# Will this change to a Trainium2 kernel pass its check?

The kernel runs 3 model parts in a row (ditl, santa, persimmon) on the 8 cores of one Trainium2 chip. It is written with Tile and Bass and kept as a source tree under src/, which a build step joins into one file. The check builds it, runs it in the instruction-level simulator with the race detector on, and compares the outputs with a reference. The source before the change passes.

## The change

~~~diff
--- a/src/common/loom.py
+++ b/src/common/loom.py
@@ -1,18 +1,31 @@
-from collections import deque
+from dataclasses import dataclass
 WARM_FROM = 2.0
+@dataclass
+class Entry:
+    scope: str
+    work: object
+    after: tuple
 class Loom:
     def __init__(self, nc, warm):
-        self.nc, self.warm, self.backlog, self.reached, self.clock = nc, warm, deque(), {}, 0.0
+        self.nc, self.warm, self.backlog, self.reached, self.clock = nc, warm, [], {}, 0.0
         self.last_copy = None
-    def later(self, scope, work):
-        self.backlog.append((scope, work))
-    def _piece(self):
-        scope, work = self.backlog[0]
-        with self.nc.named_scope(scope):
-            item = next(work, None)
+    def later(self, scope, work, after=(), low=False):
+        entry = Entry(scope, work, after)
+        at = len(self.backlog) if low else sum(not e.low for e in self.backlog)
+        entry.low = low
+        self.backlog.insert(at, entry)
+    def _due(self, entry):
+        mark, us = entry.after or (None, 0)
+        return mark is None or mark in self.reached and self.clock >= self.reached[mark] + us
+    def _piece(self, force=False):
+        entry = next((e for e in self.backlog if self._due(e)), self.backlog[0] if force and self.backlog else None)
+        if entry is None:
+            return None
+        with self.nc.named_scope(entry.scope):
+            item = next(entry.work, None)
         if item is None:
-            self.backlog.popleft()
-            self.reached[scope] = self.clock
+            self.backlog.remove(entry)
+            self.reached[entry.scope] = self.clock
             return 0.0
         if isinstance(item, str):
             self.reached[item] = self.clock
@@ -20,22 +33,27 @@
         self.clock += item
         return item
     def space(self, us):
-        while us > 0 and self.backlog:
-            us -= self._piece()
+        while us > 0 and (piece := self._piece()) is not None:
+            us -= piece
         return us
     def fill(self, us):
         us = self.space(us)
+        if us > 0:
+            self.clock += us
         if us > WARM_FROM:
             self.warm(us - WARM_FROM / 2)
-            self.clock += us
-    def run(self, work, gap):
+    def spend(self, us):
+        self.clock += us
+    def run(self, work, gap, own=False):
         for item in work:
             if item == 0:
                 self.fill(gap)
+            elif own:
+                self.spend(item)
     def until(self, mark):
         while mark not in self.reached:
             assert self.backlog, f"nothing in the backlog reaches {mark}"
-            self._piece()
+            self._piece(force=True)
     def wait(self, mark, us):
         self.until(mark)
         self.fill(us - (self.clock - self.reached[mark]))
--- a/src/program.py
+++ b/src/program.py
@@ -13,8 +13,8 @@
         self.env, arena = env, env.arena
         self.pool = stack.enter_context(env.tc.tile_pool(name="small", bufs=1))
         banks = {
-            "s1": (0, 1, 2), "s2": (3, 4, 5), "work": (4, 5), "pv": (6,), "wide": (0, 1, 2, 3), "chain": (7,),
-            "late": (4, 5, 6, 7), "values": (6, 7), "early": (5,),
+            "s1": (0, 1, 2), "s2": (3, 4, 5), "work": (4, 5), "pv": (6,), "wide": (0, 1, 2), "chain": (7,),
+            "late": (4, 5, 6, 7), "values": (6, 7), "early": (5,), "own": (6, 3),
         }
         self.roles = {name: Banks(arena, firsts, name) for name, firsts in banks.items()}
         self.scratch = {
--- a/src/santa/run.py
+++ b/src/santa/run.py
@@ -1,3 +1,5 @@
+from itertools import chain
+from src.common.loom import braid
 from src.ditl import mlp as d_mlp
 from src.ditl.config import GROUPS as D_GROUPS
 from src.persimmon import attend as p_attend
@@ -38,23 +40,23 @@
             env.stream.wait_for(arrived)
             s_load.weight(env, "w_up")
             p_load.keys(env)
+            loom.reached["s.loads"] = loom.clock
         loom.later("s.attn", s_attend.attend(env, roles, p.pool, p.scratch["s"], load_rest))
-        for c in range(SEQS // CHUNK):
-            loom.later("p.keys", p_attend.flip_keys(env, roles["work"], c))
-        loom.later("s.up_bias", fold.up_bias(env, roles["work"], p.s_columns))
-    if name == "a":
+        p.flips = chain.from_iterable(p_attend.flip_keys(env, roles["work"], c) for c in range(SEQS // CHUNK))
+        loom.later("s.up_bias", fold.up_bias(env, roles["work"], p.s_columns), after=("s.attn", 0), low=True)
         loom.wait("s.attn.a", 7)
+        loom.later("s.o.b", s_out.project_out(env, roles["own"], p.s["b"]), after=("s.attn.b", 7))
     else:
         loom.until("s.o.b")
+        loom.until("s.up_bias")
 def output(p, name):
     env, loom, banks, g = p.env, p.env.loom, p.roles["chain"], p.s[name]
     if name == "a":
-        loom.run(s_out.project_out(env, banks, g), 0.5)
+        loom.run(s_out.project_out(env, banks, g), 0.5, own=True)
     else:
         loom.later("s.up.a", s_mlp.up(env, p.roles["wide"], p.plain, p.s["a"]))
     s_out.spread(env, banks, p.pool, p.s_columns, g)
     if name == "a":
-        loom.later("s.o.b", s_out.project_out(env, p.roles["work"], p.s["b"]))
         loom.until("s.o.b")
         return
     probe = env.nc.gpsimd.tensor_copy(env.take("s_probe")[:], env["s_h_b"][:1, 0, 0, :1])
@@ -65,7 +67,7 @@
 def up(p, name):
     env, loom, late = p.env, p.env.loom, p.roles["late"]
     if name == "a":
-        loom.later("s.up.b", s_mlp.up(env, p.roles["wide"], p.line, p.s["b"]))
+        loom.later("s.up.b", braid(s_mlp.up(env, p.roles["wide"], p.line, p.s["b"]), p.flips))
         env.fill(1)
         for i in range(2):
             d_mlp.write(env, late, D_GROUPS[i], i)
~~~

## Review

The change rewrites Loom as a prioritised list, imports braid from src/common/loom.py, takes bank 3 out of wide, adds an own role on banks 6 and 3 and braids p.flips into s.up.b. How does src/santa/run.py order the queued works and the marks around lines 29 to 72?

~~~text
$ cat -n src/santa/run.py | sed -n '1,80p'
1	from src.ditl import mlp as d_mlp
2	from src.ditl.config import GROUPS as D_GROUPS
3	from src.persimmon import attend as p_attend
4	from src.persimmon import load as p_load
5	from src.persimmon import out as p_out
6	from src.persimmon import rows as p_rows
7	from src.persimmon.config import CHUNK, SEQS
8	from src.program import EXP_AND_LN
9	from src.santa import attend as s_attend
10	from src.santa import fold, project
11	from src.santa import load as s_load
12	from src.santa import mlp as s_mlp
13	from src.santa import out as s_out
14	from src.santa.config import DOWN_ORDER
15	def enter(p, name):
16	    env, loom, work, pool, s = p.env, p.env.loom, p.roles["chain"], p.pool, p.s[name]
17	    if name == "a":
18	        for tile in ("s_k", "s_v", "s_q", "s_xf"):
19	            env.take(tile)
20	        env.nc.gpsimd.memset(env["s_v"][:, :, 128:129], 1.0)
21	    d_mlp.finish(env, work, pool, p.d[name])
22	    env.fill(0.5)
23	    project.spread(env, work, pool, s)
24	    project.residual(env, p.s_columns, s)
25	    if name == "a":
26	        project.bias_diagonals(env)
27	    project.keys_and_values(env, work, s)
28	    if name == "b":
29	        loom.until("d.down.c")
30	        d_mlp.finish(env, work, pool, p.d["c"])
31	    else:
32	        loom.later("s.q.a", project.queries(env, p.roles["wide"], s))
33	def attention(p, name):
34	    env, loom, roles = p.env, p.env.loom, p.roles
35	    if name == "a":
36	        env.nc.scalar.preload_act_table_set(EXP_AND_LN)
37	        def load_rest(arrived):
38	            env.stream.wait_for(arrived)
39	            s_load.weight(env, "w_up")
40	            p_load.keys(env)
41	        loom.later("s.attn", s_attend.attend(env, roles, p.pool, p.scratch["s"], load_rest))
42	        for c in range(SEQS // CHUNK):
43	            loom.later("p.keys", p_attend.flip_keys(env, roles["work"], c))
44	        loom.later("s.up_bias", fold.up_bias(env, roles["work"], p.s_columns))
45	    if name == "a":
46	        loom.wait("s.attn.a", 7)
47	    else:
48	        loom.until("s.o.b")
49	def output(p, name):
50	    env, loom, banks, g = p.env, p.env.loom, p.roles["chain"], p.s[name]
51	    if name == "a":
52	        loom.run(s_out.project_out(env, banks, g), 0.5)
53	    else:
54	        loom.later("s.up.a", s_mlp.up(env, p.roles["wide"], p.plain, p.s["a"]))
55	    s_out.spread(env, banks, p.pool, p.s_columns, g)
56	    if name == "a":
57	        loom.later("s.o.b", s_out.project_out(env, p.roles["work"], p.s["b"]))
58	        loom.until("s.o.b")
59	        return
60	    probe = env.nc.gpsimd.tensor_copy(env.take("s_probe")[:], env["s_h_b"][:1, 0, 0, :1])
61	    env.stream.wait_for(probe.ins.name)
62	    s_load.weight(env, "w_down")
63	    p_load.weights(env)
64	    p_load.tables(env)
65	def up(p, name):
66	    env, loom, late = p.env, p.env.loom, p.roles["late"]
67	    if name == "a":
68	        loom.later("s.up.b", s_mlp.up(env, p.roles["wide"], p.line, p.s["b"]))
69	        env.fill(1)
70	        for i in range(2):
71	            d_mlp.write(env, late, D_GROUPS[i], i)
72	            loom.space(8)
73	    else:
74	        loom.space(12)
75	        d_mlp.write(env, late, D_GROUPS[2], 2)
76	    loom.until(f"s.up.{name}")
77	    if name == "b":
78	        p_load.output_weights(env)
79	def first_down(p):
80	    env, loom, wide, work = p.env, p.env.loom, p.roles["wide"], p.roles["late"]
~~~

The change imports braid from src/common/loom.py. How does braid interleave its two generators, and how do the unchanged methods take pieces from the backlog?

~~~text
$ cat -n src/common/loom.py | sed -n '1,60p'
1	from collections import deque
2	WARM_FROM = 2.0
3	class Loom:
4	    def __init__(self, nc, warm):
5	        self.nc, self.warm, self.backlog, self.reached, self.clock = nc, warm, deque(), {}, 0.0
6	        self.last_copy = None
7	    def later(self, scope, work):
8	        self.backlog.append((scope, work))
9	    def _piece(self):
10	        scope, work = self.backlog[0]
11	        with self.nc.named_scope(scope):
12	            item = next(work, None)
13	        if item is None:
14	            self.backlog.popleft()
15	            self.reached[scope] = self.clock
16	            return 0.0
17	        if isinstance(item, str):
18	            self.reached[item] = self.clock
19	            return 0.0
20	        self.clock += item
21	        return item
22	    def space(self, us):
23	        while us > 0 and self.backlog:
24	            us -= self._piece()
25	        return us
26	    def fill(self, us):
27	        us = self.space(us)
28	        if us > WARM_FROM:
29	            self.warm(us - WARM_FROM / 2)
30	            self.clock += us
31	    def run(self, work, gap):
32	        for item in work:
33	            if item == 0:
34	                self.fill(gap)
35	    def until(self, mark):
36	        while mark not in self.reached:
37	            assert self.backlog, f"nothing in the backlog reaches {mark}"
38	            self._piece()
39	    def wait(self, mark, us):
40	        self.until(mark)
41	        self.fill(us - (self.clock - self.reached[mark]))
42	def braid(main, side, every=1):
43	    for i, item in enumerate(main):
44	        yield item
45	        if i % every == every - 1:
46	            extra = next(side, None)
47	            if extra is not None:
48	                yield extra
49	    yield from side
~~~

The lines showed that src/program.py builds roles with Banks, and that braid ends by draining its side. How do Banks and Slots take memory, and what makes a stray?

~~~text
$ cat -n src/common/arena.py | sed -n '1,80p'
1	from dataclasses import dataclass
2	from concourse import bass, mybir
3	SBUF_BYTES = 200 * 1024
4	BANK_BYTES = 2048
5	BANKS = 8
6	ALIGN = 32
7	@dataclass(frozen=True)
8	class Region:
9	    name: str
10	    shape: tuple
11	    dtype: object
12	    first: str
13	    last: str
14	    at: int
15	    @property
16	    def bytes(self):
17	        n = mybir.dt.size(self.dtype)
18	        for extent in self.shape[1:]:
19	            n *= extent
20	        return -(-n // ALIGN) * ALIGN
21	def check_plan(regions, stages):
22	    when, placed = {s: i for i, s in enumerate(stages)}, []
23	    for r in regions:
24	        lo, hi, end = when[r.first], when[r.last], r.at + r.bytes
25	        assert lo <= hi and end <= SBUF_BYTES, r
26	        for other, a, b, x, y in placed:
27	            assert other != r.name and not (a < end and r.at < b and x <= hi and lo <= y), f"{r.name} meets {other}"
28	        placed.append((r.name, r.at, end, lo, hi))
29	class Arena:
30	    def __init__(self, tc, stack, regions, stages):
31	        self.regions = {r.name: r for r in regions}
32	        check_plan(regions, stages)
33	        self.when, self.now = {s: i for i, s in enumerate(stages)}, 0
34	        self.strays = set()
35	        self.sbuf = stack.enter_context(tc.tile_pool(name="arena", bufs=1))
36	        self.psum = stack.enter_context(tc.tile_pool(name="banks", bufs=1, space=bass.MemoryType.PSUM))
37	    def enter(self, stage):
38	        assert self.when[stage] >= self.now, f"{stage} comes too late"
39	        self.now = self.when[stage]
40	    def check(self, name):
41	        r = self.regions[name]
42	        if not self.when[r.first] <= self.now <= self.when[r.last]:
43	            stage = next(s for s, i in self.when.items() if i == self.now)
44	            self.strays.add(f"{name} lives {r.first}..{r.last}, used in {stage}")
45	    def take(self, name):
46	        self.check(name)
47	        r = self.regions[name]
48	        return self.sbuf.tile(list(r.shape), r.dtype, name=name, offset=r.at)
49	    def bank(self, first, shape, dtype, name):
50	        return self.psum.tile(shape, dtype, name=name, offset=first * BANK_BYTES)
51	class Banks:
52	    def __init__(self, arena, firsts, name):
53	        self.arena, self.firsts, self.name, self.turn = arena, firsts, name, 0
54	    def next(self, shape, dtype=mybir.dt.float32):
55	        first = self.firsts[self.turn % len(self.firsts)]
56	        self.turn += 1
57	        return self.arena.bank(first, shape, dtype, self.name)
58	class Slots:
59	    def __init__(self, arena, names):
60	        self.arena, self.names, self.turn = arena, names, 0
61	    def next(self, shape=None, dtype=None):
62	        r = self.arena.regions[self.names[self.turn % len(self.names)]]
63	        self.arena.check(r.name)
64	        self.turn += 1
65	        return self.arena.sbuf.tile(list(shape or r.shape), dtype or r.dtype, name=r.name, offset=r.at)
~~~

The lines of src/santa/run.py showed flip_keys moved from before s.up_bias to a side of s.up.b. What does flip_keys read and write in src/persimmon/attend.py, and does it yield anything with zero or a mark?

~~~text
$ cat -n src/persimmon/attend.py | sed -n '1,70p'
1	from concourse import mybir
2	from src.common.env import ACT, ALU, BF16, F32
3	from src.common.geometry import P
4	from src.common.linear import cost
5	from src.persimmon.config import BLOCKS, CHUNK, FRAME, SCALE, SEQS
6	X = mybir.AxisListType.X
7	def flip_keys(env, banks, c):
8	    nc, rows, half = env.nc, env[f"p_keys{c}"], CHUNK // 2
9	    cols = env.take(f"p_keys{c}")
10	    halves = [banks.next([P, half, BLOCKS, P], BF16) for _ in range(2)]
11	    for b in range(CHUNK):
12	        for block in range(BLOCKS):
13	            nc.tensor.transpose(halves[b // half][:, b % half, block, :], rows[:, b, block, :], env["ident"][:])
14	    nc.vector.tensor_copy(cols[:, :half, :, :], halves[0][:])
15	    nc.scalar.copy(cols[:, half:, :, :], halves[1][:])
16	    yield cost(CHUNK * BLOCKS, P)
17	def pairs_of_q(env, banks):
18	    nc, out, v_cols = env.nc, env["p_q_pairs"], env.take("p_v_cols")
19	    for block in range(BLOCKS):
20	        at = slice(block * P, (block + 1) * P)
21	        ps = banks.next([P, 2, SEQS], BF16)
22	        nc.tensor.transpose(ps[:, 0, :], env["p_qk"][:, 0, at], env["ident"][:SEQS, :SEQS])
23	        nc.tensor.transpose(ps[:, 1, :], env["p_v_rows"][:, at], env["ident"][:SEQS, :SEQS])
24	        for h in range(2):
25	            rows = slice(64 * h, 64 * h + 64)
26	            nc.vector.tensor_copy(out[rows, block, h, :SEQS], ps[rows, 0, :])
27	        nc.vector.tensor_copy(v_cols[:, block, :], ps[:, 1, :])
28	def scores(env, banks, pool):
29	    nc, q, out = env.nc, env["p_q_pairs"], env["p_s_cols"]
30	    ps = banks.next([P, BLOCKS, 2, FRAME])
31	    for b in range(SEQS):
32	        for block in range(BLOCKS):
33	            keys = env[f"p_keys{b // CHUNK}"][:, b % CHUNK, block, :]
34	            nc.tensor.matmul(ps[:, block, :, b], lhsT=keys, rhs=q[:, block, :, b], start=True, stop=True)
35	    env.fill(0.4)
36	    nc.vector.tensor_copy(out[:, :, :, :SEQS], ps[:, :, :, :SEQS])
37	    prod = pool.tile([SEQS, 4, 64], F32, name="p_prod")
38	    qkv = env["p_qk"]
39	    nc.vector.tensor_mul(prod[:].rearrange("f h e -> f (h e)"), qkv[:, 0, :], qkv[:, 1, :])
40	    rows = pool.tile([SEQS, 4], F32, name="p_new_rows")
41	    nc.vector.tensor_reduce(rows[:], prod[:], axis=X, op=ALU.add)
42	    new = env["p_s_new"]
43	    for h in range(2):
44	        nc.vector.tensor_copy(new[64 * h : 64 * h + SEQS, :], rows[:].rearrange("f (c h) -> f h c", h=2)[:, h, :])
45	def softmax(env, banks, pool):
46	    nc, new = env.nc, env["p_s_new"]
47	    w_rows, w_cols = env.take("p_w_rows"), env.take("p_w_cols")
48	    ps = banks.next([P, BLOCKS, P])
49	    for block in range(BLOCKS):
50	        nc.tensor.transpose(ps[:, block, :], env["p_s_cols"][:, block, :, :].rearrange("s h f -> s (h f)"), env["ident_f32"][:])
51	    env.fill(0.6)
52	    top = pool.tile([P, BLOCKS], F32, name="p_top")
53	    nc.vector.tensor_reduce(top[:], ps[:], axis=X, op=ALU.max)
54	    nc.vector.tensor_max(top[:], top[:], new[:])
55	    nc.vector.tensor_scalar(top[:], top[:], -SCALE, None, ALU.mult)
56	    total = pool.tile([P, BLOCKS], F32, name="p_total")
57	    w_new = pool.tile([P, BLOCKS], F32, name="p_w_new")
58	    for block in range(BLOCKS):
59	        bias = top[:, block : block + 1]
60	        nc.scalar.activation(w_rows[:, block, :], ps[:, block, :], ACT.Exp, bias=bias, scale=SCALE, accum_out=total[:, block : block + 1])
61	        nc.scalar.activation(w_new[:, block : block + 1], new[:, block : block + 1], ACT.Exp, bias=bias, scale=SCALE)
62	    nc.vector.tensor_add(total[:], total[:], w_new[:])
63	    nc.vector.reciprocal(total[:], total[:])
64	    nc.vector.tensor_mul(w_new[:], w_new[:], total[:])
65	    for block in range(BLOCKS):
66	        nc.vector.tensor_scalar(w_rows[:, block, :], w_rows[:, block, :], total[:, block : block + 1], None, ALU.mult)
67	    env.fill(4)
68	    back = banks.next([P, BLOCKS, P], BF16)
69	    for block in range(BLOCKS):
70	        nc.tensor.transpose(back[:, block, :], w_rows[:, block, :], env["ident"][:])
~~~

The lines of src/common/arena.py showed that arena.check covers takes by the first and last stage of each region. Which places of memory have which stages in src/santa/plan.py, for the tiles that the change may use at a new time?

~~~text
$ cat -n src/santa/plan.py | sed -n '1,80p'
1	from src.common.arena import Region
2	from src.common.env import BF16, F32
3	from src.common.geometry import P
4	TABLE = (
5	    ("s_rows", (P, 128), BF16, "d.mod", "d.down.a", 180352),
6	    ("s_cols", (P, 108), F32, "d.down.a", "s.out.b", 185248),
7	    ("s_vec_bf", (P, 108), BF16, "d.down.a", "s.out.a", 157344),
8	    ("s_w_in", (P, 16, 4, 128), BF16, "d.mod", "d.down.a", 96768),
9	    ("s_w_one", (P, 8, 4, 128), BF16, "d.down.a", "s.attn.a", 113152),
10	    ("s_bias", (P, 4), F32, "d.down.a", "s.attn.a", 163968),
11	    ("s_up_bias", (P, 8), F32, "s.out.a", "s.up.b", 73344),
12	    ("s_w_o0", (P, 16, 1024), BF16, "d.attn.a", "s.out.a", 0),
13	    ("s_w_o1", (P, 16, 1024), BF16, "d.out.c", "s.out.a", 32768),
14	    ("s_w_up", (P, 16, 1024), BF16, "s.attn.a", "s.up.b", 121344),
15	    ("s_w_down", (P, 8, 2048), BF16, "s.out.b", "p.out", 0),
16	    ("s_k", (P, 768), BF16, "d.fin.a", "s.out.a", 164000),
17	    ("s_v", (P, 6, 130), BF16, "d.fin.a", "s.out.a", 199264),
18	    ("s_q", (P, 2, 768), BF16, "d.fin.a", "s.out.a", 178848),
19	    ("s_xf", (P, 16, 96), F32, "d.fin.a", "s.down.2", 77312),
20	    ("s_y", (P, 16, 96), BF16, "s.down.5", "s.down.2", 111104),
21	    ("s_kv_own_a", (48, 2, 128), BF16, "d.fin.a", "d.fin.b", 138016),
22	    ("s_kv_in_a", (P, 3, 2, 128), BF16, "d.out.c", "s.attn.a", 83968),
23	    ("s_n1_a", (P, 8, 48), BF16, "d.fin.a", "d.down.b", 98816),
24	    ("s_h1_a", (P, 8, 8, 48), BF16, "d.out.c", "s.attn.a", 157568),
25	    ("s_mixed_a", (48, 8, 256), BF16, "d.fin.b", "s.out.a", 66304),
26	    ("s_xr_a", (P, 16, 48), BF16, "s.out.a", "s.out.a", 157568),
27	    ("s_ht_a", (P, 16, 48), BF16, "s.out.a", "s.attn.b", 102400),
28	    ("s_h_a", (P, 8, 16, 48), BF16, "d.fin.b", "s.up.a", 88576),
29	    ("s_hid_a", (P, 8, 384), BF16, "s.out.b", "p.out", 38400),
30	    ("s_yrows0", (48, 2048), BF16, "p.attn", "s.down.2", 32768),
31	    ("s_kv_own_b", (48, 2, 128), BF16, "d.fin.b", "s.out.a", 72704),
32	    ("s_kv_in_b", (P, 3, 2, 128), BF16, "d.fin.a", "s.attn.a", 111616),
33	    ("s_n1_b", (P, 8, 48), BF16, "d.fin.b", "s.out.a", 71936),
34	    ("s_h1_b", (P, 8, 8, 48), BF16, "d.fin.a", "s.attn.a", 105472),
35	    ("s_mixed_b", (48, 8, 256), BF16, "d.fin.b", "s.out.a", 165536),
36	    ("s_xr_b", (P, 16, 48), BF16, "s.out.a", "s.out.b", 100864),
37	    ("s_ht_b", (P, 16, 48), BF16, "s.out.b", "s.up.b", 36864),
38	    ("s_h_b", (P, 8, 16, 48), BF16, "s.out.a", "s.up.b", 105472),
39	    ("s_hid_b", (P, 8, 384), BF16, "s.up.b", "p.qkv", 88576),
40	    ("s_yrows2", (16, 2048), BF16, "s.down.2", "end", 0),
41	    ("s_yrows1", (48, 2048), BF16, "s.down.2", "end", 4096),
42	    ("s_part_0", (P, 8, 16, 16), BF16, "s.down.5", "p.out", 107008),
43	    ("s_part_1", (P, 8, 16, 16), BF16, "s.down.5", "s.down.2", 102912),
44	    ("s_mrow0", (P, 3, 256), BF16, "d.fin.b", "s.up.a", 191840),
45	    ("s_mrow1", (P, 3, 256), BF16, "d.fin.b", "s.up.a", 193376),
46	    ("s_kv_bias", (P, 2, 128), BF16, "d.fin.a", "d.fin.b", 138528),
47	    ("s_mt", (P, 16, 48), BF16, "s.out.a", "s.out.a", 159104),
48	    ("s_parts_0", (P, 8, 16, 16), BF16, "s.up.b", "p.attn", 94720),
49	    ("s_parts_1", (P, 8, 16, 16), BF16, "p.qkv", "s.down.2", 44544),
50	    ("s_parts_2", (P, 8, 16, 16), BF16, "p.attn", "s.down.2", 69248),
51	    ("s_parts_3", (P, 8, 16, 16), BF16, "s.up.b", "p.qkv", 191840),
52	    ("s_parts_4", (P, 8, 16, 16), BF16, "s.up.b", "p.qkv", 69248),
53	    ("s_parts_5", (P, 8, 16, 16), BF16, "s.up.b", "s.down.5", 44544),
54	    ("s_every_3", (P, 3, 2048), BF16, "p.qkv", "p.out", 48768),
55	    ("s_every_0", (P, 2, 2048), BF16, "p.attn", "end", 121088),
56	    ("s_every_2", (P, 1, 2048), BF16, "p.attn", "end", 98816),
57	    ("s_folding", (P, 512), F32, "d.down.a", "d.down.a", 80384),
58	    ("s_probe", (1, 1), BF16, "s.out.b", "s.out.b", 44544),
59	    ("s_w0", (P, 6, 384), BF16, "d.fin.b", "s.attn.b", 174240),
60	    ("s_w1", (P, 6, 384), BF16, "d.fin.b", "s.attn.b", 169632),
61	    ("s_diag0", (P, 3, 128), BF16, "d.fin.b", "s.attn.b", 70400),
62	    ("s_diag1", (P, 3, 128), BF16, "d.fin.b", "s.attn.b", 71168),
63	)
64	def regions():
65	    return [Region(*row) for row in TABLE]
~~~

Those reads showed overlaps to weigh: work (4, 5) lies inside late, and wide loses a bank. Does d_mlp.write keep a bank live across a fill?

~~~text
$ cat -n src/ditl/mlp.py | sed -n '1,80p'
1	from src.common import exchange
2	from src.common.env import ACT
3	from src.common.flip import columns_to_rows
4	from src.common.geometry import CORES, OWN, P
5	from src.common.linear import add_blocks, features_by_tokens
6	from src.ditl import modulation
7	from src.ditl.config import K, M, OUT_GROUPS
8	def up(env, banks, line, g):
9	    env.take(f"d_hid_{g.name}")
10	    hid, w = lambda: env[f"d_hid_{g.name}"], lambda: env["d_w_up"]
11	    whole = next(x for x in OUT_GROUPS.values() if g.tiles[0] in x.tiles)
12	    at = OWN * (g.tiles[0] - whole.tiles[0])
13	    h = lambda: env[f"d_h_{whole.name}"]
14	    for m in range(M):
15	        ps, bias = banks.next([P, g.cols]), env["d_bias"]
16	        def evacuate():
17	            return env.nc.scalar.activation(hid()[:, m, :], ps[:], ACT.Gelu_apprx_tanh, bias=bias[:, 3 + m : 4 + m])
18	        pair = lambda k: (w()[:, k, m * P : (m + 1) * P], h()[:, :, k, at : at + g.own])
19	        yield from line.product(ps, K, pair, g.cols, [w(), h()], [hid(), bias], "scalar", evacuate)
20	def down(env, banks, g):
21	    env.take(f"d_part_{g.name}")
22	    weight, act = lambda k, m: env["d_w_down"][:, k, m * P : (m + 1) * P], lambda k: env[f"d_hid_{g.name}"][:, k, :]
23	    def evacuate(m, ps):
24	        copy = env.nc.scalar.copy if m % 2 else env.nc.vector.tensor_copy
25	        copy(env[f"d_part_{g.name}"][:, :, m, :], ps[:].rearrange("p (r t) -> p r t", r=CORES))
26	    yield from features_by_tokens(env, banks, weight, M, range(K), act, g.cols, evacuate)
27	    exchange.scatter_columns(env, f"d_parts_{g.name}", env[f"d_part_{g.name}"][:])
28	def finish(env, banks, pool, g):
29	    n, x, y = g.own, env["d_xf"][:, :, g.mine], env.take(f"d_y_{g.name}")
30	    ps = add_blocks(env, banks, f"d_parts_{g.name}", K * n)
31	    env.fill(0.5)
32	    modulation.add_gated(env, y[:], x, ps[:].rearrange("p (k t) -> p k t", k=K), n, 5)
33	def write(env, banks, g, i):
34	    n, y = len(g.tiles), env[f"d_y_{g.name}"]
35	    rows, every = env.take(f"d_yrows{i % 2}")[: g.own, :], f"d_every{i}"
36	    ps = columns_to_rows(env, banks, lambda c: y[:, c, :], g.own, K)
37	    env.fill(0.5)
38	    env.nc.scalar.copy(rows, ps[:])
39	    exchange.gather(env, every, rows, "R (j i) n -> S (R i) j n", j=n)
40	    out = env.outs[0][g.first : g.first + g.cols, :].rearrange("(j p) n -> p j n", p=P)
41	    env.nc.gpsimd.dma_start(out=out, in_=env[every][:])
~~~

The change showed fold.up_bias made low and due after s.attn, with the later stage s.attn.b forcing it. Which tiles and banks does fold.up_bias take and read?

~~~text
$ cat -n src/santa/fold.py | sed -n '1,70p'
1	from src.common.env import ACT, ALU
2	from src.common.geometry import P
3	from src.common.linear import cost
4	from src.santa.config import HALF, K, M
5	def vectors(env):
6	    env.nc.vector.tensor_copy(env.take("s_vec_bf")[:], env["s_cols"][:])
7	def _through(env, banks, out, weight, m_tiles, columns, name, biases):
8	    first = columns.at[name][0]
9	    for m in range(m_tiles):
10	        ps = banks.next([P, 1])
11	        for k in range(K):
12	            rhs = env["s_vec_bf"][:, first + k : first + k + 1]
13	            env.nc.tensor.matmul(ps[:], lhsT=weight(k, m), rhs=rhs, start=k == 0, stop=k == K - 1)
14	        env.nc.vector.tensor_add(out()[:, m : m + 1], ps[:], biases()[:, m : m + 1])
15	        yield cost(K, 1)
16	def input_bias(env, banks, columns):
17	    first = columns.at["santa_b_q"][0]
18	    columns.flip(env, banks)
19	    vectors(env)
20	    env.take("s_bias")
21	    weight = lambda k, m: env["s_w_in"][:, k, m, :]
22	    yield from _through(env, banks, lambda: env["s_bias"], weight, 4, columns, "santa_b_a", lambda: env["s_cols"][:, first : first + 4])
23	def input_weights(env, columns):
24	    nc, gain = env.nc, columns.of(env, "santa_g_a")
25	    env.take("s_w_one")
26	    for k in range(HALF):
27	        w, one = env["s_w_in"], env["s_w_one"]
28	        flat = lambda tile, i: tile[:, i, :, :].rearrange("p m c -> p (m c)")
29	        t = env.take("s_folding")
30	        nc.scalar.activation(t[:], flat(w, k + HALF), ACT.Copy, scale=gain[:, k + HALF : k + HALF + 1])
31	        nc.vector.scalar_tensor_tensor(flat(one, k), flat(w, k), gain[:, k : k + 1], t[:], ALU.mult, ALU.add)
32	        yield 0.1
33	def up_bias(env, banks, columns):
34	    env.take("s_up_bias")
35	    weight = lambda k, m: env["s_w_up"][:, k, m * P : (m + 1) * P]
36	    yield from _through(env, banks, lambda: env["s_up_bias"], weight, M, columns, "santa_b_m", lambda: columns.of(env, "santa_b_up"))
~~~

Those lines showed that s_vec_bf ends at s.out.a, and that fold.up_bias reads it per piece; each d_mlp.write takes late before a fill. How long are the pieces that cost and accumulating yield in src/common/linear.py?

~~~text
$ cat -n src/common/linear.py | sed -n '1,80p'
1	from src.common import exchange
2	from src.common.geometry import CORES, P
3	COLUMN = 1 / 1950
4	LEAST = 0.026
5	GRAIN = 0.5
6	def cost(matmuls, columns):
7	    return matmuls * max(LEAST, columns * COLUMN + 0.002)
8	def accumulate(env, ps, pairs):
9	    for _ in accumulating(env, ps, len(pairs), lambda i: pairs[i], 0):
10	        pass
11	def accumulating(env, ps, n, pair, columns):
12	    traced = 0.0
13	    for i in range(n):
14	        lhsT, rhs = pair(i)
15	        env.nc.tensor.matmul(ps, lhsT=lhsT, rhs=rhs, start=i == 0, stop=i == n - 1)
16	        traced += cost(1, columns)
17	        if traced >= GRAIN and i < n - 1:
18	            yield traced
19	            traced = 0.0
20	    yield traced
21	def features_by_tokens(env, banks, weight, k_tiles, m_tiles, act, cols, evacuate):
22	    for m in m_tiles:
23	        ps = banks.next([P, cols])
24	        yield from accumulating(env, ps[:], k_tiles, lambda k: (weight(k, m), act(k)), cols)
25	        evacuate(m, ps)
26	def few_tokens(env, banks, weight, k_tiles, m_tiles, act, n, arrivals=None):
27	    ps = banks.next([P, m_tiles, n])
28	    for m in range(m_tiles):
29	        for k in range(k_tiles):
30	            product = env.nc.tensor.matmul(ps[:, m, :], lhsT=weight(k, m), rhs=act(k), start=k == 0, stop=k == k_tiles - 1)
31	            if arrivals:
32	                exchange.read(env, arrivals, product)
33	    return ps
34	def add_blocks(env, banks, name, n):
35	    ps, recv = banks.next([P, n]), env[name][:].rearrange("p r k t -> p r (k t)")
36	    for r in range(CORES):
37	        product = env.nc.tensor.matmul(ps[:], lhsT=env["ident"][:], rhs=recv[:, r, :], start=r == 0, stop=r == CORES - 1)
38	        exchange.read(env, name, product)
39	    return ps
~~~

The lines of src/santa/run.py showed s_mlp.up queued with p.plain for group a and p.line for group b. What do Line and Plain yield?

~~~text
$ grep -rnE . src/common/line.py
1:from src.common.linear import accumulating, cost
2:RING = 4
3:class Line:
4:    def __init__(self, env, name):
5:        self.env, self.name, self.turn = env, name, 0
6:        self.filled = [env.tc.alloc_semaphore(f"{name}_filled{i}") for i in range(RING)]
7:        self.emptied = {e: [env.tc.alloc_semaphore(f"{name}_{e}{i}") for i in range(RING)] for e in ("scalar", "vector")}
8:    def product(self, ps, n, pair, columns, reads, writes, engine, evacuate):
9:        env = self.env
10:        filled, emptied = self.filled[self.turn % RING], self.emptied[engine][self.turn % RING]
11:        self.turn += 1
12:        done = {(filled, 1): [ps[:], *(t[:] for t in reads)], (emptied, 1): [ps[:], *(t[:] for t in writes)]}
13:        with env.tc.tile_critical(name=self.name, done=done) as self.section:
14:            for i in range(n):
15:                lhsT, rhs = pair(i)
16:                last = env.nc.tensor.matmul(ps[:], lhsT=lhsT, rhs=rhs, start=i == 0, stop=i == n - 1)
17:            last.then_inc(filled, 1)
18:            getattr(env.nc, engine).wait_ge(filled, 1)
19:            evacuate().then_inc(emptied, 1)
20:        yield cost(n, columns)
21:class Plain:
22:    def __init__(self, env):
23:        self.env = env
24:    def product(self, ps, n, pair, columns, reads, writes, engine, evacuate):
25:        yield from accumulating(self.env, ps[:], n, pair, columns)
26:        evacuate()
~~~

The linear and plan lines price up_bias at 8 pieces of 16 times 0.026, which is 3.328, below the 7 set for s.o.b; Line cycles RING = 4 semaphores against three wide banks. Which lines draw from late, work, wide and the other roles?

~~~text
$ grep -rnE 'roles\[|"late"|p\.flips|p\.folded|RING|\.line\b|wide|late\b|HOLD' src
src/ditl/run.py:20:    env, work = p.env, p.roles["work"]
src/ditl/run.py:34:    env, work, wide, pool = p.env, p.roles["work"], p.roles["wide"], p.pool
src/ditl/run.py:37:    p.columns_of_x, p.own_x = d_first.columns(env, wide, pool), d_first.own_columns(env, (p.roles["pv"], p.roles["chain"]))
src/ditl/run.py:48:def modulate(p):
src/ditl/run.py:49:    env, work, wide, pool, columns = p.env, p.roles["work"], p.roles["wide"], p.pool, p.d_columns
src/ditl/run.py:79:        loom.later("d.up.a", d_mlp.up(env, p.roles["wide"], p.plain, p.d["a"]))
src/ditl/run.py:81:    env, work, g = p.env, p.roles["chain" if name == "a" else "late"], OUT_GROUPS[name]
src/ditl/run.py:93:    env, loom, wide, work, s_cols = p.env, p.env.loom, p.roles["wide"], p.roles["work"], p.s_columns
src/ditl/run.py:95:    p.folded = chain(fold.input_bias(env, work, s_cols), fold.input_weights(env, s_cols))
src/ditl/run.py:96:    loom.later("d.down.a", braid(d_mlp.down(env, wide, p.d["a"]), p.folded, 2))
src/ditl/run.py:97:    loom.later("d.up.b", d_mlp.up(env, wide, p.plain, p.d["b"]))
src/ditl/run.py:98:    loom.later("d.down.b", d_mlp.down(env, wide, p.d["b"]))
src/ditl/run.py:100:        loom.later(f"d.up.{name}", d_mlp.up(env, wide, p.line, p.d[name]))
src/ditl/run.py:101:        loom.later(f"d.down.{name}", d_mlp.down(env, wide, p.d[name]))
src/ditl/attend.py:4:from src.common.linear import accumulate, cost, features_by_tokens
src/ditl/attend.py:34:        accumulate(env, ps[:, j % 4, :], [*pairs, (env["ones"][:], env["d_v_bias"][:])])
src/ditl/attend.py:54:    shift, units = attention.row_shift(env, roles["s2"]), []
src/ditl/attend.py:58:    fillers = [(("shift", 0), queries_or_keys(env, roles["early"], GROUPS[1], 0, False)), (("third", 0), values(env, roles["values"]))]
src/schedule.py:24:    yield "d.mod", lambda: ditl.modulate(p)
src/schedule.py:44:    env.loom = Loom(env.nc, warmer(env, program.roles["pv"]))
src/common/pace.py:44:        late = deadline[0] == "third" and self.at["second"][0] > deadline[1]
src/common/pace.py:46:        if filler and late and not (first and ahead["first"] < DRY):
src/common/line.py:2:RING = 4
src/common/line.py:6:        self.filled = [env.tc.alloc_semaphore(f"{name}_filled{i}") for i in range(RING)]
src/common/line.py:7:        self.emptied = {e: [env.tc.alloc_semaphore(f"{name}_{e}{i}") for i in range(RING)] for e in ("scalar", "vector")}
src/common/line.py:10:        filled, emptied = self.filled[self.turn % RING], self.emptied[engine][self.turn % RING]
src/common/arena.py:38:        assert self.when[stage] >= self.now, f"{stage} comes too late"
src/common/linear.py:8:def accumulate(env, ps, pairs):
src/common/attention.py:85:        "first": lambda u: maxima(env, cfg, roles["s1"], pool, u), "shift": lambda u: _shift(env, slots, u),
src/common/attention.py:86:        "third": lambda u: blend(env, cfg, roles["pv"], pool, u.w, u), "second": lambda u: weights(env, cfg, roles["s2"], u.w, u),
src/santa/project.py:4:from src.common.linear import accumulate, features_by_tokens
src/santa/project.py:23:    accumulate(env, ps[:].rearrange("t m c -> t (m c)"), [*pairs, (env["ones"][:, : g.own], flat)])
src/santa/run.py:16:    env, loom, work, pool, s = p.env, p.env.loom, p.roles["chain"], p.pool, p.s[name]
src/santa/run.py:32:        loom.later("s.q.a", project.queries(env, p.roles["wide"], s))
src/santa/run.py:43:            loom.later("p.keys", p_attend.flip_keys(env, roles["work"], c))
src/santa/run.py:44:        loom.later("s.up_bias", fold.up_bias(env, roles["work"], p.s_columns))
src/santa/run.py:50:    env, loom, banks, g = p.env, p.env.loom, p.roles["chain"], p.s[name]
src/santa/run.py:54:        loom.later("s.up.a", s_mlp.up(env, p.roles["wide"], p.plain, p.s["a"]))
src/santa/run.py:57:        loom.later("s.o.b", s_out.project_out(env, p.roles["work"], p.s["b"]))
src/santa/run.py:66:    env, loom, late = p.env, p.env.loom, p.roles["late"]
(56 lines in all)
~~~

The lines showed that up(b) holds a late bank over env.fill(0.5), where the fourth flip can draw banks 4 and 5. Line 81 of src/ditl/run.py gives late to group bc: how many late banks does src/ditl/out.py draw?

~~~text
$ cat -n src/ditl/out.py | sed -n '1,60p'
1	from src.common import exchange
2	from src.common.attention import turn_rows
3	from src.common.geometry import P
4	from src.common.linear import few_tokens
5	from src.common.norm import column_norm
6	from src.ditl import modulation
7	from src.ditl.config import EPS, GROUPS, K
8	def project_out(env, banks, pool, g, arrived=lambda name: None):
9	    n, w, x = g.own, env["d_w_o"], env["d_xf"][:, :, g.mine]
10	    mixed, rounded, at = env.take(f"d_mt{'w' * (n > 48)}")[:, :, :n], env.take(f"d_xr_{g.name}"), 0
11	    for part in (p for p in GROUPS if set(p.tiles) <= set(g.tiles)):
12	        rows = env[f"d_mixed_{part.name}"]
13	        env.loom.run(turn_rows(env, banks, mixed[:, :, at : at + part.own], f"d_mixed_{part.name}", rows, part.own), 0.3)
14	        at += part.own
15	    arrived(env.loom.last_copy)
16	    env.fill(0.4)
17	    each = K if n * K <= 512 else K // 2
18	    for m in range(0, K, each):
19	        ps = few_tokens(env, banks, lambda k, i: w[:, k, (m + i) * P : (m + i + 1) * P], K, each, lambda k: mixed[:, k, :], n)
20	        env.fill(1.2 if m + each == K else 0)
21	        modulation.add_gated(env, x[:, m : m + each, :], x[:, m : m + each, :], ps[:], n, 2, m)
22	        env.nc.scalar.copy(rounded[:, m : m + each, :], x[:, m : m + each, :])
23	def spread(env, banks, pool, columns, g):
24	    own = env.take(f"d_ht_{g.name}")
25	    column_norm(env, banks, pool, own[:], env["d_xf"][:, :, g.mine], env[f"d_xr_{g.name}"], K, g.own, EPS, True, env["d_gain"][:, K:])
26	    exchange.gather_columns(env, f"d_h_{g.name}", own[:])
27	    return modulation.add_gated_bias(env, pool, env["d_xf"][:, :, g.mine], g.own, 5, columns.of(env, "ditl_b_down"))
~~~

Line 13 of src/ditl/out.py draws late in turn_rows for each part, few_tokens once or twice by n * K against 512, and column_norm draws from it too. What K, groups and shape of d_mixed fix that count, and does src/ditl/run.py draw late elsewhere?

~~~text
$ grep -rnE '^[A-Z_]+ = |Group\(|d_out\.|"late"|\bwork\b.*(p\.d|g\b)|"d_mixed_|"d_yrows|"d_every|"d_y_|def output' src/ditl
src/ditl/first.py:6:ON_ACT = (1,)
src/ditl/config.py:3:WIDTH = 1024
src/ditl/config.py:4:K = WIDTH // 128
src/ditl/config.py:5:TOKENS = 1024
src/ditl/config.py:6:TILES = TOKENS // 128
src/ditl/config.py:7:MINE = TOKENS // 8
src/ditl/config.py:8:HIDDEN = 4096 // 8
src/ditl/config.py:9:M = HIDDEN // 128
src/ditl/config.py:10:HEADS = 2
src/ditl/config.py:11:HEAD = 64
src/ditl/config.py:12:EPS = 1e-6
src/ditl/config.py:13:GROUPS = (Group((0, 1, 2), "a"), Group((3, 4, 5), "b"), Group((6, 7), "c"))
src/ditl/config.py:14:OUT_GROUPS = {"a": GROUPS[0], "bc": Group((3, 4, 5, 6, 7), "bc")}
src/ditl/config.py:15:ATTENTION = Shape(width=HEAD, scale=0.125, causal=False, keys=TOKENS)
src/ditl/config.py:16:COLUMNS = (("ditl_b_q", 1), ("ditl_b_k", 1), ("ditl_b_v", 1), ("ditl_b_up", 4), ("ditl_b_o", 8), ("ditl_b_down", 8))
src/ditl/config.py:17:SHARDS = {
src/ditl/mlp.py:29:    n, x, y = g.own, env["d_xf"][:, :, g.mine], env.take(f"d_y_{g.name}")
src/ditl/mlp.py:34:    n, y = len(g.tiles), env[f"d_y_{g.name}"]
src/ditl/mlp.py:35:    rows, every = env.take(f"d_yrows{i % 2}")[: g.own, :], f"d_every{i}"
src/ditl/plan.py:4:TABLE = (
src/ditl/plan.py:39:    ("d_mixed_a", (48, 8, 128), BF16, "start", "d.out.a", 74688),
src/ditl/plan.py:46:    ("d_y_a", (P, 8, 48), BF16, "d.fin.a", "s.up.a", 195168),
src/ditl/plan.py:48:    ("d_mixed_b", (48, 8, 128), BF16, "start", "d.out.c", 154080),
src/ditl/plan.py:52:    ("d_y_b", (P, 8, 48), BF16, "d.fin.b", "s.up.a", 65536),
src/ditl/plan.py:57:    ("d_mixed_c", (32, 8, 128), BF16, "start", "d.out.c", 182176),
src/ditl/plan.py:61:    ("d_y_c", (P, 8, 32), BF16, "d.fin.b", "s.up.b", 104960),
src/ditl/plan.py:62:    ("d_yrows0", (48, 1024), BF16, "s.up.a", "s.up.b", 102912),
src/ditl/plan.py:63:    ("d_yrows1", (48, 1024), BF16, "s.up.a", "s.up.a", 44544),
src/ditl/plan.py:64:    ("d_every0", (P, 3, 1024), BF16, "s.out.b", "s.up.b", 48768),
src/ditl/plan.py:65:    ("d_every1", (P, 3, 1024), BF16, "s.out.b", "s.up.b", 54912),
src/ditl/plan.py:66:    ("d_every2", (P, 2, 1024), BF16, "s.out.b", "s.down.5", 32768),
src/ditl/run.py:49:    env, work, wide, pool, columns = p.env, p.roles["work"], p.roles["wide"], p.pool, p.d_columns
src/ditl/run.py:61:        for _ in d_attend.queries_or_keys(env, work, g, m, m == 1):
src/ditl/run.py:80:def output(p, name):
src/ditl/run.py:81:    env, work, g = p.env, p.roles["chain" if name == "a" else "late"], OUT_GROUPS[name]
src/ditl/run.py:85:    d_out.project_out(env, work, p.pool, g, load_rest if name == "bc" else lambda name: None)
src/ditl/run.py:89:    d_out.spread(env, work, p.pool, p.d_columns, g)
src/ditl/attend.py:6:ROWS = (slice(0, HEAD), slice(HEAD, 2 * HEAD))
src/ditl/attend.py:7:OTHERS = (slice(HEAD, P), slice(0, HEAD))
src/ditl/attend.py:8:SHIFT = (slice(HEAD, HEAD + 1), slice(0, 1))
(43 lines in all)
~~~

Those lines give six late draws for bc: two turns, two few_tokens as 80 times 8 exceeds 512, two norms; writes 0, 1, 2 then land on banks 6, 7, 4, if unread run.py lines add none. Open: lines 82 to 84 and 86 to 88 of src/ditl/run.py and the library code of tile_critical were not read. Does the check report a cycle around bank 4?

## Verdict

1. The change moves flip_keys from before s.up_bias into s.up.b through braid. Before, output("a") ran until s.o.b, so the flips were finished before up() wrote through late.
2. src/santa/run.py 74: space(12) costs 3 * (16 * 0.198923 + 12 * 0.067641) = 11.983, below 12, so a fourth product runs and the next piece is the fourth flip.
3. d_mlp.write (mlp.py 36-38) draws a late bank for columns_to_rows, calls env.fill(0.5), then reads the bank on scalar. That fill runs the flip, which draws work banks 4 and 5.
4. Late draws: output("bc") makes 2 turns, 2 few_tokens (80 * 8 above 512) and 2 norms, so 6; the three writes get indices 6, 7, 8, which are banks 6, 7, 4. Lines 82-84 and 86-88 of src/ditl/run.py were not read.
5. The flip's transposes likely wait for the write's scalar.copy to release bank 4. That copy follows the flip's scalar.copy, which waits for those transposes: a cycle.
6. s_vec_bf: up_bias needs 3.328, below 7, so it ends in s.out.a.
7. Three wide banks with RING 4: semaphore clearing was not read, so it stays open with less weight.

Forecast: deadlock.

## The check

~~~text
tile_stack_ditl_santa_persimmon.py: 45 modules, 1991 lines
E   concourse.bass_interp.DeadlockException: Deadlock detected!
E   Tile work_4016 (needed by I-4023, InstMatmult from src/persimmon/attend.py:13) is waiting for a slot of tag 'offset=8192 bytes=2048 bufs=1 align_bytes=32' of pool 'banks' (bufs=1); all of that tag's slots are held by late_4004.
E   Tile p_keys3_4014 (needed by I-4029, InstTensorCopy from src/persimmon/attend.py:14) is waiting for a slot of tag 'offset=185696 bytes=3072 bufs=1 align_bytes=32' of pool 'arena' (bufs=1); all of that tag's slots are held by p_keys3_2538.
E   If the tiles on a line above must be live at the same time, raise bufs= for their tag or give some of them another tag.
E   If tiles on the same bytes must be live at the same time, give one of them other bytes, for example with offset= or a larger ring window.
Core 0 deadlocked waiting for tile slot work_4016 (space=PSUM, bytes=262144, tag=Some("offset=8192 bytes=2048 bufs=1 align_bytes=32_banks_98")) in I-4023
Core 0 deadlocked waiting for tile slot p_keys3_4014 (space=SB, bytes=393216, tag=Some("offset=185696 bytes=3072 bufs=1 align_bytes=32_arena_95")) in I-4029
(cores stuck: [0]; every core's waits and its program are in check.log)
1 failed
~~~

## Finding the cause

The check reports a deadlock at bank 4, offset 8192, where late_4004 holds the slot that work_4016 needs, as step 5 of the verdict weighed. Which lines of the changed src/ draw from own, late and pv, so that a free pair of banks for the flips can be read off?

~~~text
$ grep -rnE 'roles\["(own|late|pv|values|work|early)"\]|"own"|flips' src
src/ditl/run.py:20:    env, work = p.env, p.roles["work"]
src/ditl/run.py:34:    env, work, wide, pool = p.env, p.roles["work"], p.roles["wide"], p.pool
src/ditl/run.py:37:    p.columns_of_x, p.own_x = d_first.columns(env, wide, pool), d_first.own_columns(env, (p.roles["pv"], p.roles["chain"]))
src/ditl/run.py:49:    env, work, wide, pool, columns = p.env, p.roles["work"], p.roles["wide"], p.pool, p.d_columns
src/ditl/run.py:93:    env, loom, wide, work, s_cols = p.env, p.env.loom, p.roles["wide"], p.roles["work"], p.s_columns
src/ditl/attend.py:58:    fillers = [(("shift", 0), queries_or_keys(env, roles["early"], GROUPS[1], 0, False)), (("third", 0), values(env, roles["values"]))]
src/schedule.py:44:    env.loom = Loom(env.nc, warmer(env, program.roles["pv"]))
src/common/attention.py:86:        "third": lambda u: blend(env, cfg, roles["pv"], pool, u.w, u), "second": lambda u: weights(env, cfg, roles["s2"], u.w, u),
src/santa/run.py:45:        p.flips = chain.from_iterable(p_attend.flip_keys(env, roles["work"], c) for c in range(SEQS // CHUNK))
src/santa/run.py:46:        loom.later("s.up_bias", fold.up_bias(env, roles["work"], p.s_columns), after=("s.attn", 0), low=True)
src/santa/run.py:48:        loom.later("s.o.b", s_out.project_out(env, roles["own"], p.s["b"]), after=("s.attn.b", 7))
src/santa/run.py:68:    env, loom, late = p.env, p.env.loom, p.roles["late"]
src/santa/run.py:70:        loom.later("s.up.b", braid(s_mlp.up(env, p.roles["wide"], p.line, p.s["b"]), p.flips))
src/santa/run.py:82:    env, loom, wide, work = p.env, p.env.loom, p.roles["wide"], p.roles["late"]
src/santa/run.py:91:    env, work = p.env, p.roles["late"]
src/santa/run.py:101:    p_out.project_out(p.env, p.roles["late"])
src/santa/attend.py:27:    place_keys(env, roles["work"], a)
src/santa/attend.py:28:    shift = attention.diagonal_shift(env, roles["work"], scratch["diag"])
src/santa/attend.py:30:    fillers = [(("first", HEADS), _later_keys(env, roles["work"], roles["chain"], b, then))]
src/persimmon/run.py:7:    env, work = p.env, p.roles["late"]
src/persimmon/run.py:21:    env, work, pool = p.env, p.roles["late"], p.pool
src/program.py:17:            "late": (4, 5, 6, 7), "values": (6, 7), "early": (5,), "own": (6, 3),
~~~

The check's message names late_4004 as holder and I-4023 as the waiting transpose, but no reader of late_4004. Which lines of check.log name late_4004, work_4016 or the instructions that wait behind them?

~~~text
$ grep -rnE 'late_4004|work_4016|I-4023|I-4029|mlp.py:38|mlp.py:36|attend.py:15' check.log
4:Core 0, ins I-4024, InstMatmult from src/persimmon/attend.py:13 deadlocked waiting for instruction I-4023, InstMatmult from src/persimmon/attend.py:13 to start in instruction I-4024
5:Core 0, ins I-4025, InstMatmult from src/persimmon/attend.py:13 deadlocked waiting for instruction I-4023, InstMatmult from src/persimmon/attend.py:13 to start in instruction I-4025
7:Core 0, ins I-4026, InstMatmult from src/persimmon/attend.py:13 deadlocked waiting for instruction I-4023, InstMatmult from src/persimmon/attend.py:13 to start in instruction I-4026
11:Core 0, ins I-4027, InstMatmult from src/persimmon/attend.py:13 deadlocked waiting for instruction I-4023, InstMatmult from src/persimmon/attend.py:13 to start in instruction I-4027
15:Core 0, ins I-4028, InstMatmult from src/persimmon/attend.py:13 deadlocked waiting for instruction I-4023, InstMatmult from src/persimmon/attend.py:13 to start in instruction I-4028
19:Core 0, ins I-4030, InstTensorCopy from src/persimmon/attend.py:15 deadlocked waiting for instruction I-4023, InstMatmult from src/persimmon/attend.py:13 to complete in instruction I-4030
20:Core 0, ins I-4030, InstTensorCopy from src/persimmon/attend.py:15 deadlocked waiting for instruction I-4027, InstMatmult from src/persimmon/attend.py:13 to complete in instruction I-4030
21:Core 0, ins I-4030, InstTensorCopy from src/persimmon/attend.py:15 deadlocked waiting for instruction I-4024, InstMatmult from src/persimmon/attend.py:13 to complete in instruction I-4030
22:Core 0, ins I-4030, InstTensorCopy from src/persimmon/attend.py:15 deadlocked waiting for instruction I-4028, InstMatmult from src/persimmon/attend.py:13 to complete in instruction I-4030
23:Core 0, ins I-4030, InstTensorCopy from src/persimmon/attend.py:15 deadlocked waiting for instruction I-4025, InstMatmult from src/persimmon/attend.py:13 to complete in instruction I-4030
24:Core 0, ins I-4030, InstTensorCopy from src/persimmon/attend.py:15 deadlocked waiting for instruction I-4026, InstMatmult from src/persimmon/attend.py:13 to complete in instruction I-4030
25:Core 0, ins I-4031, InstTensorCopy from src/ditl/mlp.py:38 deadlocked waiting for instruction I-4030, InstTensorCopy from src/persimmon/attend.py:15 to start in instruction I-4031
26:Core 0, ins I-4032, InstRemoteDMABroadcastHostgenTriggerAnt from src/common/exchange.py:20 deadlocked waiting for instruction I-4031, InstTensorCopy from src/ditl/mlp.py:38 to complete in instruction I-4032
48:Core 0, ins I-4045, BassTileCriticalSection from src/common/line.py:13 deadlocked waiting for instruction I-4031, InstTensorCopy from src/ditl/mlp.py:38 to start in instruction I-4045
78:Core 0, ins I-4076, InstMatmult from src/persimmon/attend.py:13 deadlocked waiting for instruction I-4023, InstMatmult from src/persimmon/attend.py:13 to start in instruction I-4076
[cut]
~~~

The verdict left lines 82 to 84 and 86 to 88 of src/ditl/run.py open, on which the count of six late draws for group bc rests. What does output do there between project_out and spread?

~~~text
$ cat -n src/ditl/run.py | sed -n '70,105p'
70	    env.fill(4)
71	def attention(p, name):
72	    env, loom = p.env, p.env.loom
73	    if name == "a":
74	        s_load.output_weight(env, 0)
75	        loom.wait("d.attn.a", 9)
76	    else:
77	        loom.until("d.attn.c")
78	        env.fill(5)
79	        loom.later("d.up.a", d_mlp.up(env, p.roles["wide"], p.plain, p.d["a"]))
80	def output(p, name):
81	    env, work, g = p.env, p.roles["chain" if name == "a" else "late"], OUT_GROUPS[name]
82	    def load_rest(copied):
83	        env.stream.wait_for(copied)
84	        s_load.output_weight(env, 1)
85	    d_out.project_out(env, work, p.pool, g, load_rest if name == "bc" else lambda name: None)
86	    if name == "a":
87	        up_bias, w_up = p.d_columns.of(env, "ditl_b_up"), env["d_w_up"]
88	        modulation.bias_through(env, work, env["d_bias"][:, 3:7], lambda k, m: w_up[:, k, m * P : (m + 1) * P], 4, 3, up_bias)()
89	    d_out.spread(env, work, p.pool, p.d_columns, g)
90	    if name == "bc":
91	        env.loom.until("d.up.a")
92	def plan_mlp(p):
93	    env, loom, wide, work, s_cols = p.env, p.env.loom, p.roles["wide"], p.roles["work"], p.s_columns
94	    p.p_columns.flip(env, work)
95	    p.folded = chain(fold.input_bias(env, work, s_cols), fold.input_weights(env, s_cols))
96	    loom.later("d.down.a", braid(d_mlp.down(env, wide, p.d["a"]), p.folded, 2))
97	    loom.later("d.up.b", d_mlp.up(env, wide, p.plain, p.d["b"]))
98	    loom.later("d.down.b", d_mlp.down(env, wide, p.d["b"]))
99	    for name in "c":
100	        loom.later(f"d.up.{name}", d_mlp.up(env, wide, p.line, p.d[name]))
101	        loom.later(f"d.down.{name}", d_mlp.down(env, wide, p.d[name]))
~~~

Lines 82 to 88 of src/ditl/run.py draw nothing more from late for bc, so its six draws stand, and check.log closes the cycle: I-4031 waits for I-4030, which waits for I-4023. Does the kernel pass once the flips draw their banks from own, which is (6, 3)?

The message names work_4016, waiting for bank 4 (offset 8192) held by late_4004. In up("b"), space(12) runs four products and three flips (line 74 of the file before the change), then d_mlp.write for group c transposes into late_4004; its late index is 8 (six draws for bc, two writes), hence bank 4. Its env.fill(0.5) at src/ditl/mlp.py 37 runs the fourth flip, whose transposes I-4023 to I-4028, those of its second half, need bank 4 for work_4016. The reader of late_4004, I-4031 (mlp.py 38), stands on scalar behind the flip's copy I-4030 (attend.py 15), which waits for I-4023: a cycle. The change set it off by braiding p.flips, drawn from roles["work"] at src/santa/run.py 45, into s.up.b at line 70.

~~~diff
--- a/src/santa/run.py
+++ b/src/santa/run.py
@@ -42,7 +42,7 @@
             p_load.keys(env)
             loom.reached["s.loads"] = loom.clock
         loom.later("s.attn", s_attend.attend(env, roles, p.pool, p.scratch["s"], load_rest))
-        p.flips = chain.from_iterable(p_attend.flip_keys(env, roles["work"], c) for c in range(SEQS // CHUNK))
+        p.flips = chain.from_iterable(p_attend.flip_keys(env, roles["own"], c) for c in range(SEQS // CHUNK))
         loom.later("s.up_bias", fold.up_bias(env, roles["work"], p.s_columns), after=("s.attn", 0), low=True)
         loom.wait("s.attn.a", 7)
         loom.later("s.o.b", s_out.project_out(env, roles["own"], p.s["b"]), after=("s.attn.b", 7))
~~~

The kernel likely builds and passes: the flips use banks 6 and 3, the third write holds bank 4 over its fill, and the products of s.up.b use banks 0, 1 and 2. The semaphore ring of four over three banks is the remaining risk.

~~~text
tile_stack_ditl_santa_persimmon.py: 45 modules, 1991 lines
Relative error of output 0 in the simulator: 2.257e-03
Relative error of output 1 in the simulator: 4.509e-03
Relative error of output 2 in the simulator: 5.110e-03
1 passed
~~~

## Why

In src/santa/run.py the change braids p.flips, drawn from role work (banks 4 and 5), into s.up.b. In up("b"), d_mlp.write transposes group c into late_4004 in bank 4, then calls env.fill(0.5) before its scalar copy reads that tile. The fill runs a flip whose transpose I-4023 needs bank 4 for work_4016. The copy I-4031, which reads late_4004, stands behind the flip's copy I-4030, which waits for I-4023, so Tile's scheduler reported a deadlock at the build. Changing only the flips' role from work to own (banks 6 and 3) made the check pass.

In these runs, the kernel failed when a piece run by the fill inside d_mlp.write drew the bank held there for a later read, and passed when the pieces run there drew other banks.

Read before the verdict: src/santa/run.py:1-80, src/common/loom.py:1-60, src/common/arena.py:1-80, src/persimmon/attend.py:1-70, src/santa/plan.py:1-80, src/ditl/mlp.py:1-80, src/santa/fold.py:1-70, src/common/linear.py:1-80, src/ditl/out.py:1-60.
